# Will this change to a Trainium2 kernel pass its check?

The kernel runs 3 model parts in a row (internvit, dcn, santa) on the 8 cores of one Trainium2 chip. It is written with Tile and Bass and kept as a source tree under src/, which a build step joins into one file. The check builds it, runs it in the instruction-level simulator with the race detector on, and compares the outputs with a reference. The source before the change passes.

## The change

~~~diff
--- a/src/common/exchange.py
+++ b/src/common/exchange.py
@@ -38,10 +38,9 @@
         sem = self.next_sem()
         for arm, rank in arms(self.tc):
             to = Route(arm, 0)
-            if rank:
-                for out, mine in pieces(rank):
-                    self.cc.remote_dma(out, mine, remote_sem=sem, pid=to.pid, routing_id=to.routing_id, dma_engine_mask=to.engines)
-            else:
-                arrivals = [Route(arm, 0, sender).engines.bit_count() * len(list(pieces(sender))) for sender in range(1, CORES)]
+            for out, mine in pieces(rank):
+                self.cc.remote_dma(out, mine, remote_sem=sem, pid=to.pid, routing_id=to.routing_id, dma_engine_mask=to.engines)
+            if rank == 0:
+                arrivals = [Route(arm, 0, sender).engines.bit_count() * len(list(pieces(sender))) for sender in range(CORES)]
                 self.cc.wait_inc(sem, sum(arrivals), acquire=[whole])
 
--- a/src/common/rows.py
+++ b/src/common/rows.py
@@ -4,58 +4,36 @@
 from src.common.transpose import turn
 def blocks(n):
     return [slice(i, min(i + 32, n)) for i in range(0, n, 32)]
-class Rows:
-    def __init__(self, name, at, width):
-        self.name, self.width, self.at = name, width, slice(at, at + 64)
-    def landing(self, first, last):
-        return Buf(self.name, [P, CORES, self.width], BF16, first, last)
+class Far:
+    def __init__(self, name, rows, width, start=0):
+        self.name, self.rows, self.width, self.start, self.tensor = name, rows, width, start, None
+    def __call__(self, env):
+        if self.tensor is None:
+            self.tensor = env.nc.dram_tensor(f"{self.name}_far", [self.rows, self.width], BF16)
+        return self.tensor[:, :]
+    def store(self, env, out):
+        env.nc.sync.dma_start(out=out[self.start : self.start + self.rows, :], in_=self(env))
+class FarRows:
+    def __init__(self, far, width, cuts, rows=64, split=False, part=0, parts=1, at=0):
+        self.far, self.width, self.cuts, self.split, self.part, self.parts = far, width, cuts, split, part, parts
+        self.sides = (0, 1) if split and rows == 128 else (0,)
+        self.rows, self.at = rows, slice(at, at + rows)
     def own(self, first, last):
-        return Buf(f"{self.name}_own", [P, self.width], BF16, first, last)
+        return Buf(f"{self.far.name}_own", [P, self.width], BF16, first, last)
     def mine(self, env):
-        return env.sb[f"{self.name}_own"][self.at, :]
-    def whole(self, env):
-        return env.sb[self.name][self.at, :, :]
+        return env.sb[f"{self.far.name}_own"][self.at, :]
     def pieces(self, env, rank):
-        return [(env.sb[self.name][self.at, rank, :], self.mine(env))]
+        column = (rank % 2 * self.parts + self.part) * self.width if self.split else 0
+        for first, n, row in self.cuts:
+            for s in self.sides:
+                unit = rank if not self.split else rank // 2 * len(self.sides) + s
+                to, at = row - self.far.start + unit * n, 64 * s + first
+                yield self.far(env)[to : to + n, column : column + self.width], self.mine(env)[at : at + n]
     def turn(self, env, ring, src):
-        chunks = src.shape[1]
-        ps = ring.next([P, chunks, P], BF16)
-        for c in range(chunks):
+        ps = ring.next([P, self.width // P, P], BF16)
+        for c in range(self.width // P):
             turn(env, ps[self.at, c, :], src[:, c, :])
         return ps[self.at].rearrange("p c d -> p (c d)")
-    def store(self, env, out, piece, n, queues):
-        cols = out.rearrange("(q i) (h k f) -> k h i q f", i=n, h=2, k=2)[piece]
-        for i in blocks(n):
-            for h in (0, 1):
-                rows = env.sb[self.name][self.at.start + i.start : self.at.start + i.stop, h::2, :]
-                queues[h % len(queues)].dma_start(out=cols[h][i], in_=rows)
-class FarRows:
-    def __init__(self, name, width, cuts, start=0, split=False):
-        self.name, self.width, self.start, self.split, self.far = name, width, start, split, None
-        self.sides, self.cuts = (0, 1) if split else (0,), cuts
-        self.rows = 64 * len(self.sides)
-    def own(self, first, last):
-        return Buf(f"{self.name}_own", [self.rows, self.width], BF16, first, last)
-    def mine(self, env):
-        return env.sb[f"{self.name}_own"][:]
-    def whole(self, env):
-        if self.far is None:
-            self.far = env.nc.dram_tensor(f"{self.name}_far", [CORES * 64, self.width * len(self.sides)], BF16)
-        return self.far[:, :]
-    def pieces(self, env, rank):
-        cols = slice(rank % 2 * self.width, (rank % 2 + 1) * self.width) if self.split else slice(None)
-        for first, n, row in self.cuts:
-            for s in self.sides:
-                core = rank // 2 * 2 + s if self.split else rank
-                to, at = row - self.start + core * n, 64 * s + first
-                yield self.whole(env)[to : to + n, cols], self.mine(env)[at : at + n]
-    def turn(self, env, ring, src):
-        ps = ring.next([self.rows, self.width // P, P], BF16)
-        for c in range(self.width // P):
-            turn(env, ps[:, c, :], src[:, c, :])
-        return ps[:].rearrange("p c d -> p (c d)")
-    def store(self, env, out):
-        env.nc.sync.dma_start(out=out[self.start : self.start + CORES * 64, :], in_=self.whole(env))
 class PairedRows:
     def __init__(self, name, width):
         self.name, self.width = name, width
--- a/src/dcn/flow.py
+++ b/src/dcn/flow.py
@@ -2,6 +2,7 @@
 from src.dcn import first, rest
 from src.dcn.norm import Norm
 from src.internvit import back
+from src.santa import norm as santa
 from src.santa.config import MINE
 def columns(env):
     ring, sb = env.banks.ring("dcn"), env.sb
@@ -23,6 +24,8 @@
     results.send_second_half_of_y0(env)
     rest.cross1(env, ring, norm)
     deep = rest.deep3(env, ring, {0: [norm.statistics, norm.gain]})
+    results.store_far(env, "y0_1", env.outs[0], ["dcn_statsr"])
+    santa.prepare(env)
     norm.inverse(MINE)
     norm.scale(MINE)
     return norm, deep
--- a/src/results.py
+++ b/src/results.py
@@ -1,13 +1,15 @@
 from src.common.kinds import ENG
 from src.common.routes import arms
-from src.common.rows import FarRows, PairedRows, Rows
+from src.common.rows import Far, FarRows, PairedRows
 from src.common.tokens import CUTS
 from src.santa.config import PAIR
-Y0 = (PairedRows("y0_0", 1024), FarRows("y0_1", 1024, CUTS[1], 512))
-Y1, Y2 = FarRows("y1", 1024, CUTS[0], split=True), (Rows("y2", 0, 512), Rows("y2", 64, 512))
+FAR = {"y0_1": Far("y0_1", 512, 1024, 512), "y1": Far("y1", 512, 2048), "y2": Far("y2", 192, 2048)}
+Y0 = (PairedRows("y0_0", 1024), FarRows(FAR["y0_1"], 1024, CUTS[1]))
+Y1 = FarRows(FAR["y1"], 1024, CUTS[0], rows=128, split=True)
+Y2 = [FarRows(FAR["y2"], 512, [(0, PAIR, 0)], rows=PAIR, split=True, part=i, parts=2, at=64 * i) for i in (0, 1)]
 def buffers():
-    out = [Y0[0].landing("dcn_first", "sa_finish"), Y0[1].own("dcn_deep2", "sa_finish"), Y1.own("sa_norm", "sa_finish")]
-    return out + [Y2[0].landing("sa_norm", "sa_finish"), Y2[0].own("sa_norm", "sa_finish")]
+    out = [Y0[0].landing("dcn_first", "sa_finish"), Y0[1].own("dcn_deep2", "sa_finish")]
+    return out + [Y1.own("sa_norm", "sa_finish"), Y2[0].own("sa_norm", "sa_finish")]
 class FirstHalfOfY0:
     def __init__(self, env):
         self.env, self.ring, self.turned = env, env.banks.ring("y0_0"), []
@@ -20,9 +22,6 @@
         for _, rank in arms(self.env.tc, (ENG.SP,)):
             if rank == 0:
                 Y0[0].store(self.env, self.env.outs[0], CUTS[0], slice(slots[0], slots[-1] + 1))
-def clear_y2(env):
-    for yT in ("sa_yT0", "sa_yT1"):
-        env.nc.gpsimd.memset(env.sb[yT][:, :, PAIR:], 0.0)
 def send_y1(env):
     env.nc.scalar.copy(Y1.mine(env), Y1.turn(env, env.banks.ring("y1"), env.sb["dcn_y1"]))
     send(env, Y1)
@@ -30,22 +29,15 @@
     env.nc.scalar.copy(Y0[1].mine(env), Y0[1].turn(env, env.banks.ring("y0_1"), env.sb["iv_yT1"]))
     send(env, Y0[1])
 def send(env, rows):
-    env.exchange.send_to_zero(lambda rank: rows.pieces(env, rank), rows.whole(env))
-def store_far_rows(env):
+    env.exchange.send_to_zero(lambda rank: rows.pieces(env, rank), rows.far(env))
+def store_far(env, name, out, after=()):
     for _, rank in arms(env.tc, (ENG.SP,)):
         if rank == 0:
-            for rows, out in ((Y0[1], env.outs[0]), (Y1, env.outs[1])):
-                for to, mine in rows.pieces(env, 0):
-                    env.nc.sync.dma_start(out=to, in_=mine)
-                rows.store(env, out)
+            if after:
+                env.nc.sync.keepalive_nop([env.nc.sync.lower_ap(env.sb[n][:]) for n in after])
+            FAR[name].store(env, out)
 def send_y2(env, half):
     rows = Y2[half]
-    ps = rows.turn(env, env.banks.ring("y2"), env.sb[f"sa_yT{half}"])
-    env.nc.vector.tensor_copy(rows.mine(env), ps)
-    env.nc.vector.tensor_copy(rows.pieces(env, 0)[0][0], ps)
+    env.nc.vector.tensor_copy(rows.mine(env), rows.turn(env, env.banks.ring("y2"), env.sb[f"sa_yT{half}"]))
     send(env, rows)
-def store_y2(env):
-    for _, rank in arms(env.tc, (ENG.SP, ENG.Activation)):
-        for i, rows in enumerate(Y2 if rank == 0 else ()):
-            rows.store(env, env.outs[2], i, PAIR, (env.nc.sync, env.nc.scalar))
 
--- a/src/santa/finish.py
+++ b/src/santa/finish.py
@@ -9,7 +9,7 @@
         nc.tensor.matmul(ps[:, c, :], *bias, start=c == 0, stop=False)
     for r in range(8):
         nc.tensor.matmul(flat, env.consts.identity[:], sb[f"sa_recv{half}"][:, r, :], start=False, stop=r == 7)
-    out = sb[f"sa_yT{half}"][:, :, 0:PAIR].rearrange("p c (s t) -> p c s t", s=2)
+    out = sb[f"sa_yT{half}"][:].rearrange("p c (s t) -> p c s t", s=2)
     x = norm.tokens(env, slice(half * chunks, (half + 1) * chunks))
     nc.vector.tensor_add(out, ps[:].rearrange("p c (s t) -> p c s t", s=2), x)
 
--- a/src/santa/flow.py
+++ b/src/santa/flow.py
@@ -5,11 +5,10 @@
 from src.santa import finish, mlp, norm
 from src.santa.config import MINE, OTHERS
 def tokens(env, y0, dcn, deep):
-    norm.prepare(env)
     halves = [(slice(4 * g, 4 * g + 4), ps) for g, ps in enumerate(deep)]
     for chunks, ps in halves:
         dcn.join(MINE, chunks, ps)
-        norm.gain(env, chunks)
+    norm.gain(env)
     env.exchange.gather(env.sb["sa_hall"][:], env.sb["sa_x"][:], "R p c t -> S p R c t")
     env.stream.enter("sa_norm", depth=8, after=["sa_hall"])
     statistics = norm.Statistics(env, env.banks.ring("sa_small"))
@@ -30,7 +29,6 @@
         if i == 0:
             spread.combine()
     y0.store(range(4))
-    results.clear_y2(env)
     return spread
 def perceptron(env, spread):
     sb, banks = env.sb, env.banks.ids("sa_up")
@@ -41,7 +39,7 @@
     results.send_y1(env)
     first.finish()
     mlp.up(env, banks[3:] + banks[:3], range(3, 8))
-    results.store_far_rows(env)
+    results.store_far(env, "y1", env.outs[1])
     for half in (0, 1):
         mlp.down(env, half, env.banks.ids("sa_down"))
         env.exchange.scatter(sb[f"sa_recv{half}"][:], sb[f"sa_part{half}"][:].rearrange("p s n t -> p s (n t)"))
@@ -51,5 +49,5 @@
         finish.total(env, half, ring)
         results.send_y2(env, half)
         warm.keep(env, env.banks.ids("sa_warm")[0], 5 * (1 - half), sb["sa_wdown_0"][:, 0, 0:512])
-    results.store_y2(env)
+    results.store_far(env, "y2", env.outs[2])
 
--- a/src/santa/norm.py
+++ b/src/santa/norm.py
@@ -7,10 +7,10 @@
 def prepare(env):
     for i, name in enumerate(("g_m", "b_m")):
         env.nc.vector.tensor_copy(env.sb["sa_x"][:, :, PAIR + i], env.vectors.cols(f"santa_{name}"))
-def gain(env, chunks):
-    g = repeat(repeat(env.vectors.cols("santa_g_m")[:, chunks], 2, 2), 3, OWN)
-    out = env.sb["sa_x"][:, chunks, 0:PAIR].rearrange("p m (s t) -> p m s t", s=2)
-    env.nc.vector.tensor_mul(out, tokens(env, chunks), g)
+def gain(env):
+    g = repeat(repeat(env.vectors.cols("santa_g_m"), 2, 2), 3, OWN)
+    out = env.sb["sa_x"][:, :, 0:PAIR].rearrange("p m (s t) -> p m s t", s=2)
+    env.nc.vector.tensor_mul(out, tokens(env), g)
 class Statistics:
     def __init__(self, env, ring):
         self.env, self.nc, self.sb = env, env.nc, env.sb
--- a/src/santa/plan.py
+++ b/src/santa/plan.py
@@ -8,7 +8,7 @@
         out += [
             Buf(f"sa_part{half}", [128, 8, 4, 48], BF16, "sa_down", "sa_finish"),
             Buf(f"sa_recv{half}", [128, 8, 192], BF16, "sa_norm", "sa_finish"),
-            Buf(f"sa_yT{half}", [128, 4, 64], BF16, "sa_norm", "sa_finish"),
+            Buf(f"sa_yT{half}", [128, 4, 48], BF16, "sa_norm", "sa_finish"),
         ]
     return out + [
         Buf("sa_x", [128, 8, 50], BF16, "dcn_deep3", "sa_finish"),
--- a/src/schedule.py
+++ b/src/schedule.py
@@ -61,8 +61,8 @@
         back.second_half(env)
         y0 = dcn_flow.columns(env)
     env.order.mark("third left", env.exchange.left)
-    with meet([sb[n][:] for n in ("dcn_hid2s", "dcn_statsr", "sa_hall", "sa_statsr")] + [results.Y0[1].whole(env)], 5, "fourth"):
+    with meet([sb[n][:] for n in ("dcn_hid2s", "dcn_statsr", "sa_hall", "sa_statsr")] + [results.FAR["y0_1"](env)], 5, "fourth"):
         spread = sa_flow.tokens(env, y0, *dcn_flow.tokens(env))
-    with meet([sb[n][:] for n in ("sa_recv0", "sa_recv1", results.Y2[0].name)] + [results.Y1.whole(env)], 5, "fifth"):
+    with meet([sb[n][:] for n in ("sa_recv0", "sa_recv1")] + [results.FAR[n](env) for n in ("y1", "y2")], 5, "fifth"):
         sa_flow.perceptron(env, spread)
 
~~~

## Review

The diff rewrites send_to_zero in src/common/exchange.py so that rank 0 also sends to itself and waits for its own arrivals. How do next_sem and the wait in this file number the semaphores, and which queue issues remote_dma?

~~~text
$ cat -n src/common/exchange.py | sed -n '1,60p'
1	from contextlib import contextmanager
2	from src.common.rank import CORES, GROUP
3	from src.common.routes import Route, arms
4	class Exchange:
5	    def __init__(self, tc):
6	        self.tc, self.cc, self.left = tc, None, None
7	    @contextmanager
8	    def open(self, landing, transfers, stream):
9	        with self.tc.collective(replica_groups=GROUP, shared_outs=landing, sems=transfers + 1, stream=stream) as self.cc:
10	            self.used, self.sources, self.counted = 0, [], 0
11	            yield
12	            assert self.used == transfers, (self.used, transfers)
13	            if len(self.sources) > self.counted:
14	                self.leave()
15	    def leave(self):
16	        new, self.counted = self.sources[self.counted :], len(self.sources)
17	        inc = len(new) * self.tc.nc.gpsimd.remote_dma_broadcast_local_sem_inc
18	        self.left = self.cc.wait_inc(self.cc.sems[0], inc, acquire_for_writing=new, block_collective=True)
19	    def next_sem(self):
20	        self.used += 1
21	        return self.cc.sems[self.used]
22	    def _broadcast(self, out, mine, **form):
23	        sem = self.next_sem()
24	        inc = self.cc.remote_dma_broadcast_einops(out, mine, remote_sem=sem, local_sem=self.cc.sems[0], **form)
25	        self.sources.append(mine)
26	        self.cc.wait_inc(sem, inc, acquire=[out])
27	    def gather(self, out, mine, pattern="R p f -> S p R f"):
28	        self._broadcast(out, mine, repeat=pattern)
29	    def scatter(self, out, mine, pattern="R p S f -> S p R f"):
30	        self._broadcast(out, mine, rearrange=pattern)
31	    def swap(self, landing, mine, slots=False):
32	        sem = self.next_sem()
33	        for arm, rank in arms(self.tc):
34	            to, out = Route(arm, rank ^ 1), landing[:, rank % 2, :] if slots else landing
35	            self.cc.remote_dma(out, mine, remote_sem=sem, pid=to.pid, routing_id=to.routing_id, dma_engine_mask=to.engines)
36	            self.cc.wait_inc(sem, Route(arm, rank, rank ^ 1).engines.bit_count(), acquire=[landing])
37	    def send_to_zero(self, pieces, whole):
38	        sem = self.next_sem()
39	        for arm, rank in arms(self.tc):
40	            to = Route(arm, 0)
41	            if rank:
42	                for out, mine in pieces(rank):
43	                    self.cc.remote_dma(out, mine, remote_sem=sem, pid=to.pid, routing_id=to.routing_id, dma_engine_mask=to.engines)
44	            else:
45	                arrivals = [Route(arm, 0, sender).engines.bit_count() * len(list(pieces(sender))) for sender in range(1, CORES)]
46	                self.cc.wait_inc(sem, sum(arrivals), acquire=[whole])
~~~

These lines number one semaphore per call from next_sem, and the wait at line 46 sums engines.bit_count() of Route(arm, 0, sender) times len(list(pieces(sender))); the queue issuing remote_dma is not shown. With sender 0 now included, what do Route and arms, imported at line 3, give for a route from rank 0 to itself, and do the sent and expected counts agree?

~~~text
$ cat -n src/common/routes.py | sed -n '1,40p'
1	from concourse.libnrt import TRN2_NUM_CORES_PER_NODE, PhysicalAddress, get_dma_mask_from_physical, logical_to_physical_core_id
2	from src.common.kinds import ENG
3	from src.common.rank import CORES
4	ARMS = 4 * TRN2_NUM_CORES_PER_NODE
5	class Route:
6	    def __init__(self, arm, to, sender=None):
7	        first = arm.logical % TRN2_NUM_CORES_PER_NODE // CORES * CORES
8	        physical = [logical_to_physical_core_id(first + r, arm.node_id_4 & 1, trn_type="TRN2") for r in range(CORES)]
9	        self.pid, self.routing_id = PhysicalAddress.from_phys(physical[to]).pnc, arm.pa.rid
10	        self.engines = get_dma_mask_from_physical(physical[arm.logical % CORES if sender is None else sender], physical[to])
11	def arms(tc, engines=(ENG.Pool,)):
12	    for arm in tc.SwitchCoreId(list(engines), n=ARMS):
13	        yield arm, arm.logical % CORES
~~~

The mask for rank 0 to itself is get_dma_mask_from_physical(physical[0], physical[0]) on both sides (sender None resolves to the arm's own rank), so the counts agree; arms defaults to the Pool engine. Following the new self-send from exchange.py: how does the library implement remote_dma, wait_inc, get_dma_mask_from_physical and keepalive_nop, which the diff adds to src/results.py?

~~~text
$ grep -rnE 'def (remote_dma|wait_inc|get_dma_mask_from_physical|keepalive_nop|lower_ap|collective|dram_tensor)\b' lib/concourse
(library or docs, not printed)
~~~

The result places wait_inc at tile.py 727, remote_dma at tile.py 1108, the mask at libnrt.py 702 and keepalive_nop in bass_primitives_rust.pyi 177. Hazards open: the same-core mask, the wait of store_far, reads of own buffers, and order of writes by seven remote cores. What does wait_inc acquire in tile.py, and for which tiles does it give order?

~~~text
$ cat -n lib/concourse/tile.py | sed -n '727,806p'
(library or docs, not printed)
~~~

The docstring in tile.py 737-782 says that once acquire= names a buffer that peers wrote, the accesses which this core makes to it afterwards wait for the arrivals, and asks that the call follow the transfers which this core itself adds to the announced set; the new send_to_zero keeps that order. From tile.py 1108: does remote_dma permit a send to the issuing core, and what does it record for its source and destination?

~~~text
$ cat -n lib/concourse/tile.py | sed -n '1108,1187p'
(library or docs, not printed)
~~~

remote_dma requires its destination in shared_outs and releases its source by a DMA-complete semaphore that Tile assigns unless local_sem names one; the lines contain no refusal of a self-send, and they do not show how a read of the destination is tracked. From the libnrt.py 702 result: what mask does a core get for a route to itself, and is it non-empty with the count send_to_zero assumes?

~~~text
$ cat -n lib/concourse/libnrt.py | sed -n '696,760p'
(library or docs, not printed)
~~~

The mask function gives a same-core route to _dma_mask_for, from rid and se_id alone; its value is not shown, but sender and waiter use the same call. The larger hazard is store_far, new in src/dcn/flow.py, holding SP until dcn_statsr. From the Norm that this flow imports: where is dcn_statsr written, and what stands between that write and the keepalive_nop?

~~~text
$ cat -n src/dcn/norm.py | sed -n '1,75p'
1	from src.common import halves
2	from src.common.kinds import ACT, ALU, repeat
3	from src.common.tokens import OWN
4	from src.dcn.config import CHUNKS, EPS
5	MINE = CHUNKS // 2
6	FIRST = MINE // 2
7	def sides(ap):
8	    dims = " ".join("abc"[: len(ap.shape) - 2])
9	    return ap.rearrange(f"p {dims} (s t) -> p {dims} s t", t=OWN)
10	class Norm:
11	    def __init__(self, env, ring):
12	        self.env, self.nc, self.sb = env, env.nc, env.sb
13	        self.means, self.squares = ring.next([128, 2, 2 * OWN]), ring.next([128, 2 * OWN])
14	        self.c, self.sq = self.sb["dcn_c"], self.sb["dcn_sq"]
15	    def product(self, ps, chunks):
16	        z = self.sb["dcn_z"][:, : chunks.stop - chunks.start]
17	        self.nc.vector.tensor_mul(z, ps[:], self.sb["dcn_pair"][:, chunks].rearrange("p m s t -> p m (s t)"))
18	        return z
19	    def first(self, ps):
20	        z = self.product(ps, slice(0, FIRST))
21	        self.nc.vector.tensor_add(self.sb["dcn_x2"][:], z, self.sb["dcn_x1own"][:, :FIRST])
22	    def pivot(self):
23	        nc, sb, pivot, out = self.nc, self.sb, self.sb["dcn_pivot"], self.means[:, 0, :]
24	        for m in range(FIRST):
25	            nc.tensor.matmul(out, self.env.consts.mean[FIRST * 128][:], sb["dcn_x2"][:, m, :], start=m == 0, stop=m == FIRST - 1)
26	        nc.scalar.copy(pivot[:], out)
27	        nc.vector.tensor_sub(sb["dcn_x1p"][:], sb["dcn_x1own"][:, FIRST:], repeat(pivot[:], 1, MINE - FIRST))
28	    def rest(self, ps, chunks):
29	        z = self.product(ps, chunks)
30	        self.nc.vector.tensor_add(self.c[:, chunks], z, self.sb["dcn_x1p"][:, chunks.start - FIRST : chunks.stop - FIRST])
31	        self.square(chunks)
32	    def center_first(self):
33	        self.nc.vector.tensor_sub(self.c[:, :FIRST], self.sb["dcn_x2"][:], repeat(self.sb["dcn_pivot"][:], 1, FIRST))
34	        self.square(slice(0, FIRST))
35	    def square(self, chunks):
36	        self.nc.scalar.activation(self.sq[:, chunks], self.c[:, chunks], ACT.Square)
37	    def statistics(self):
38	        nc, sb, weights = self.nc, self.sb, self.env.consts.mean[MINE * 128][:]
39	        mean, stats, ss = self.means[:, 1, :], sb["dcn_stats"], sb["dcn_ss"]
40	        for m in range(FIRST, MINE):
41	            if m == FIRST + 2:
42	                self._squares(range(0, m), weights)
43	            nc.tensor.matmul(mean, weights, self.c[:, m, :], start=m == FIRST, stop=m == MINE - 1)
44	        self._squares(range(FIRST + 2, MINE), weights)
45	        nc.vector.tensor_add(stats[:, 0, :], mean, sb["dcn_pivot"][:])
46	        nc.scalar.activation(ss[:], mean, ACT.Square)
47	        nc.vector.tensor_sub(stats[:, 1, :], self.squares[:], ss[:])
48	        self.env.exchange.swap(sb["dcn_statsr"][:], stats[:])
49	    def _squares(self, chunks, weights):
50	        for m in chunks:
51	            self.nc.tensor.matmul(self.squares[:], weights, self.sq[:, m, :], start=m == 0, stop=m == MINE - 1)
52	    def gain(self):
53	        g = self.env.vectors.spread("dcn_g_n", 2 * OWN)
54	        self.nc.vector.tensor_mul(self.c[:], self.c[:], g)
55	    def inverse(self, tokens):
56	        view = lambda name: sides(self.sb[name][:])
57	        mine, other, scratch = (view(n)[:, :, :, tokens] for n in ("dcn_stats", "dcn_statsr", "dcn_scratch"))
58	        total, pivot = view("dcn_total")[:, :, tokens], view("dcn_pivot")[:, :, tokens]
59	        halves.combine(self.env, view("dcn_inv")[:, :, tokens], total, scratch, mine, other, EPS)
60	        self.nc.vector.scalar_tensor_tensor(total, total, 0.5, pivot, ALU.mult, ALU.subtract)
61	    def scale(self, tokens):
62	        mean, inv = (sides(self.sb[f"dcn_{n}"][:])[:, :, tokens] for n in ("total", "inv"))
63	        c, t, u = (sides(self.sb[f"dcn_{n}"][:])[:, :, :, tokens] for n in "ctu")
64	        g = repeat(repeat(self.env.vectors.cols("dcn_g_n"), 2, 2), 3, len(range(OWN)[tokens]))
65	        self.nc.vector.tensor_mul(u, repeat(mean, 1, MINE), g)
66	        self.nc.vector.tensor_sub(t, c, u)
67	        self.nc.vector.tensor_mul(u, t, repeat(inv, 1, MINE))
68	    def join(self, tokens, chunks, deep):
69	        u, y1 = (sides(self.sb[name][:])[:, chunks, :, tokens] for name in ("dcn_u", "dcn_y1"))
70	        self.nc.vector.tensor_add(y1, u, sides(deep[:])[:, :, :, tokens])
~~~

dcn_statsr is filled by the swap at src/dcn/norm.py line 48, whose wait is at exchange.py line 36, and statistics is handed to rest.deep3 before store_far, so the nop comes behind it in program order. The env.stream.enter call in the diff's context lines leads to the stream source: which queue carries its loads, and can the SP arm with the nop stand ahead of a load that the statistics need?

~~~text
$ cat -n src/common/stream.py | sed -n '1,75p'
1	from collections import Counter
2	from src.common.arena import Buf
3	from src.common.kinds import BF16
4	RING = 8
5	class Weight:
6	    def __init__(self, name, w, need, last, per=1, early="load", folded=None):
7	        self.name, self.w, self.per = name, w, per
8	        self.k, self.n = w.shape
9	        self.early, self.need, self.last, self.folded = early, need, last, folded
10	    def buffers(self):
11	        n, shape, whole = self.k // 128 // self.per, [128, self.per, self.n], (self.last, self.need)
12	        ends = [(self.folded, self.folded) if self.folded and 2 * i >= n else whole for i in range(n)]
13	        return [Buf(f"{self.name}_{i}", shape, BF16, None, *ends[i], self.early) for i in range(n)]
14	    def loads(self):
15	        rows = 128 * self.per
16	        for i in range(self.k // rows):
17	            yield f"{self.name}_{i}", self.w[i * rows : (i + 1) * rows, :].rearrange("(c p) n -> p c n", p=128)
18	class Stream:
19	    def __init__(self, env):
20	        self.env = env
21	        self.sems = [env.tc.alloc_semaphore(f"stream{i}") for i in range(RING)]
22	        self.turn = 0
23	        self.waiting, self.per = [], {}
24	    def add(self, first, weights):
25	        self.per = {w.name: w.per for w in weights}
26	        self.waiting = first + [load for w in weights for load in w.loads()]
27	    def chunk(self, name, c):
28	        per = self.per[name]
29	        return self.env.sb[f"{name}_{c // per}"][:, c % per, :]
30	    def enter(self, stage, depth=1, behind=None, after=(), upto=None):
31	        plan, names = self.env.sb.plan, [name for name, _ in self.waiting]
32	        n = next((i for i, name in enumerate(names) if name == upto or plan.at[plan.born[name]] > plan.at[stage]), len(names))
33	        now, self.waiting = self.waiting[:n], self.waiting[n:]
34	        if now:
35	            self.issue([(self.env.sb[name][:], src) for name, src in now], depth, behind, [self.env.sb[n][:] for n in after], f"stream_{now[0][0]}")
36	    def issue(self, loads, depth, behind, after, name):
37	        nc, counts, flying, done = self.env.nc, Counter(), [], {}
38	        with self.env.tc.tile_critical(name=name, done=done) as section:
39	            if behind:
40	                self.env.order.hold(section, behind)
41	            if after:
42	                nc.sync.keepalive_nop([nc.sync.lower_ap(ap) for ap in after])
43	            for out, src in loads:
44	                if len(flying) >= depth:
45	                    nc.sync.wait_ge(*flying[-depth])
46	                sem = self.sems[self.turn % RING]
47	                self.turn += 1
48	                counts[sem.num] += 16
49	                flying.append((sem, counts[sem.num]))
50	                nc.sync.dma_start(out=out, in_=src).then_inc(sem, 16)
51	                done[flying[-1]] = [out, *after]
52	                after = []
~~~

The stream loads run on SP in a tile_critical, and a load waits for an earlier one once depth loads are in flight (lines 44-45); a nop in front of them on SP delays them, and its own dependencies precede it in the trace. Two y2 waits now acquire the same whole tensor, and the self-route mask remains unread. From _dma_mask_for, named in libnrt.py, and from wait_inc's two announcements on one buffer: what do these lines state?

~~~text
$ grep -rnE 'def _dma_mask_for|dma_engine_mask.*(zero|empty|same|own core|own engines)|[Ss]elf-send|send to (itself|its own core)|same buffer.*(acquire|wait_inc)|acquire.*(same buffer|overlap|twice|second|both)|MAX_SEM|SEM(APHORE)?_MAX|(announce|arrival)s?.*(same buffer|overlap|one buffer|earlier wait)' lib/concourse
(library or docs, not printed)
~~~

The grep points to _dma_mask_for at libnrt.py 690 but states nothing of the mask or of two announcements on one buffer; the latter stays open. The diff makes gain call tokens(env) without chunks and makes src/dcn/flow.py import src.santa.norm. From that hunk in src/santa/norm.py: does tokens have a default, what does it read, and do the imports form a cycle?

~~~text
$ cat -n src/santa/norm.py | sed -n '1,50p'
1	from src.common import halves
2	from src.common.kinds import repeat
3	from src.dcn.norm import sides
4	from src.santa.config import EPS, HALF, MINE, OWN, PAIR
5	def tokens(env, chunks=slice(None)):
6	    return sides(env.sb["dcn_y1"][:])[:, chunks, :, MINE]
7	def prepare(env):
8	    for i, name in enumerate(("g_m", "b_m")):
9	        env.nc.vector.tensor_copy(env.sb["sa_x"][:, :, PAIR + i], env.vectors.cols(f"santa_{name}"))
10	def gain(env, chunks):
11	    g = repeat(repeat(env.vectors.cols("santa_g_m")[:, chunks], 2, 2), 3, OWN)
12	    out = env.sb["sa_x"][:, chunks, 0:PAIR].rearrange("p m (s t) -> p m s t", s=2)
13	    env.nc.vector.tensor_mul(out, tokens(env, chunks), g)
14	class Statistics:
15	    def __init__(self, env, ring):
16	        self.env, self.nc, self.sb = env, env.nc, env.sb
17	        self.means, self.squares = (ring.next([128, 2, OWN]) for _ in range(2))
18	        self.weights = env.consts.mean[HALF * 128][:]
19	    def mean(self):
20	        x, c, sq = tokens(self.env), self.sb["sa_c"][:], self.sb["sa_sq"][:]
21	        for m in range(HALF):
22	            self.nc.tensor.matmul(self.means[:], self.weights, x[:, m], start=m == 0, stop=m == HALF - 1)
23	        self.nc.vector.tensor_sub(c.rearrange("p m (s t) -> p m s t", s=2), x, repeat(self.means[:], 1, HALF))
24	        self.nc.vector.tensor_mul(sq, c, c)
25	    def variance(self):
26	        stats = self.sb["sa_stats"]
27	        for m in range(HALF):
28	            out = self.squares[:].rearrange("p s t -> p (s t)")
29	            self.nc.tensor.matmul(out, self.weights, self.sb["sa_sq"][:, m, :], start=m == 0, stop=m == HALF - 1)
30	        for i, ps in enumerate((self.means, self.squares)):
31	            self.nc.scalar.copy(stats[:, i, :], ps[0:1].rearrange("p s t -> p (s t)"))
32	    def send(self):
33	        self.env.exchange.gather(self.sb["sa_statsr"][:], self.sb["sa_stats"][:], "R p k t -> S p R k t")
34	class Spread:
35	    def __init__(self, env):
36	        self.env, self.nc, self.sb = env, env.nc, env.sb
37	        self.rows, self.parts = self.sb["sa_rows"], self.sb["sa_rows_parts"]
38	    def combine(self):
39	        mine, other = (self.sb["sa_statsr"][:, h::2].rearrange("p q k t -> p k q t") for h in (0, 1))
40	        halves.combine(self.env, self.rows[:, 0], self.rows[:, 1], self.sb["sa_scratch"][:], mine, other, EPS)
41	        high, low = self.parts[:, 0], self.parts[:, 1]
42	        self.nc.vector.tensor_copy(high, self.rows[:])
43	        self.nc.vector.tensor_sub(low, self.rows[:], high)
44	    def spread(self, ring):
45	        ps = ring.next([128, 2, 4, PAIR])
46	        for i in (0, 1):
47	            rhs = self.parts[:, i].rearrange("p k q t -> p (k q t)")
48	            self.nc.tensor.matmul(ps[:].rearrange("p k q t -> p (k q t)"), self.env.consts.ones[:], rhs, start=i == 0, stop=i == 1)
49	        self.nc.vector.tensor_copy(self.sb["sa_inv"][:], ps[:, 0])
50	        self.nc.vector.tensor_copy(self.sb["sa_total"][:], ps[:, 1])
~~~

tokens defaults to the whole slice at src/santa/norm.py line 5, so gain(env) is well formed, and line 3's import from src.dcn.norm does not lead to src/dcn/flow.py in these lines. From the earlier grep result, _dma_mask_for is at libnrt.py 690: is the mask of a core's route to itself non-empty, and does anything there refuse it?

~~~text
$ cat -n lib/concourse/libnrt.py | sed -n '636,700p'
(library or docs, not printed)
~~~

The mask depends on rid and se_id, and the trn2 branch (lines 681-686) has physical cores p and p^1 as siblings of one se, so the self mask equals a sibling's mask; its number is not printed. From the names the diff removes or moves: does src/ still use a removed name, and where are dcn_statsr, sa_x, sa_yT, y0_1 and the stream stages set?

~~~text
$ grep -rnE 'clear_y2|store_y2|store_far|import.*\bRows\b|dcn_statsr|"sa_x"|sa_yT|stream\.enter|^CUTS|nc\.sync\.|second_half_of_y0|norm\.(prepare|gain)|deep3\(|\.whole\(|^PAIR|^MINE' src
src/internvit/front.py:67:        env.stream.enter("iv_attend0", depth=8, after=["iv_mixr0"], upto="dcn_wd3_7")
src/internvit/front.py:69:        env.stream.enter("iv_up0", depth=8, after=["iv_h2all0", "iv_mixr1"], upto="sa_wup_7")
src/schedule.py:41:    env.stream.enter("load", depth=8, upto="dcn_wc1_15")
src/schedule.py:64:    with meet([sb[n][:] for n in ("dcn_hid2s", "dcn_statsr", "sa_hall", "sa_statsr")] + [results.Y0[1].whole(env)], 5, "fourth"):
src/schedule.py:66:    with meet([sb[n][:] for n in ("sa_recv0", "sa_recv1", results.Y2[0].name)] + [results.Y1.whole(env)], 5, "fifth"):
src/dcn/norm.py:5:MINE = CHUNKS // 2
src/dcn/norm.py:48:        self.env.exchange.swap(sb["dcn_statsr"][:], stats[:])
src/dcn/norm.py:57:        mine, other, scratch = (view(n)[:, :, :, tokens] for n in ("dcn_stats", "dcn_statsr", "dcn_scratch"))
src/dcn/config.py:5:PAIRED = {"dcn_w_c1": 1, "dcn_b_c1": 0, "dcn_w_d2": 1, "dcn_b_d2": 0, "dcn_w_d3": 1, "dcn_b_d3": 0, "dcn_g_n": 0, "dcn_b_n": 0}
src/dcn/flow.py:21:    env.stream.enter("dcn_deep2", depth=8, behind="third left", upto="sa_wdown_3")
src/dcn/flow.py:23:    results.send_second_half_of_y0(env)
src/dcn/flow.py:25:    deep = rest.deep3(env, ring, {0: [norm.statistics, norm.gain]})
src/dcn/plan.py:23:        Buf("dcn_statsr", [128, 2, 128], F32, "dcn_deep2", "sa_norm"),
src/dcn/rest.py:4:PAIR = 2 * OWN
src/dcn/rest.py:35:def deep3(env, ring, between):
src/common/tokens.py:2:CUTS = {0: ((0, 48, 0), (48, 16, 384)), 1: ((0, 64, 512),)}
src/common/stream.py:42:                nc.sync.keepalive_nop([nc.sync.lower_ap(ap) for ap in after])
src/common/stream.py:45:                    nc.sync.wait_ge(*flying[-depth])
src/common/stream.py:50:                nc.sync.dma_start(out=out, in_=src).then_inc(sem, 16)
src/common/rows.py:51:                yield self.whole(env)[to : to + n, cols], self.mine(env)[at : at + n]
src/common/rows.py:58:        env.nc.sync.dma_start(out=out[self.start : self.start + CORES * 64, :], in_=self.whole(env))
src/common/rows.py:77:                    env.nc.sync.dma_start(out=to[d][i, slots], in_=env.sb[self.name][at + i.start : at + i.stop, slots, :])
src/results.py:3:from src.common.rows import FarRows, PairedRows, Rows
src/results.py:23:def clear_y2(env):
src/results.py:24:    for yT in ("sa_yT0", "sa_yT1"):
src/results.py:29:def send_second_half_of_y0(env):
src/results.py:33:    env.exchange.send_to_zero(lambda rank: rows.pieces(env, rank), rows.whole(env))
src/results.py:34:def store_far_rows(env):
src/results.py:39:                    env.nc.sync.dma_start(out=to, in_=mine)
src/results.py:43:    ps = rows.turn(env, env.banks.ring("y2"), env.sb[f"sa_yT{half}"])
src/results.py:47:def store_y2(env):
src/santa/norm.py:9:        env.nc.vector.tensor_copy(env.sb["sa_x"][:, :, PAIR + i], env.vectors.cols(f"santa_{name}"))
src/santa/norm.py:12:    out = env.sb["sa_x"][:, chunks, 0:PAIR].rearrange("p m (s t) -> p m s t", s=2)
src/santa/config.py:3:PAIR = 2 * OWN
src/santa/config.py:5:MINE = slice(1, 48, 2)
src/santa/config.py:11:PAIRED = {"santa_g_m": 0, "santa_b_m": 0, "santa_b_down": 0}
src/santa/flow.py:8:    norm.prepare(env)
src/santa/flow.py:12:        norm.gain(env, chunks)
src/santa/flow.py:13:    env.exchange.gather(env.sb["sa_hall"][:], env.sb["sa_x"][:], "R p c t -> S p R c t")
src/santa/flow.py:14:    env.stream.enter("sa_norm", depth=8, after=["sa_hall"])
(46 lines in all)
~~~

The grep shows the removed names in src/results.py and places that the diff edits, though 6 of 46 lines are not printed. It gives dcn_statsr life from dcn_deep2 to sa_norm (src/dcn/plan.py 23) and CUTS of 48, 16 and 64 rows. Left open are two y2 waits on one tensor and the mask's number. Does the changed kernel pass the check?

## Verdict

1. The change lets rank 0 send to itself, lands y2 in DRAM, stores y0_1 earlier on SP, and merges gain. 2. Counts: each call takes its own semaphore (exchange.py 19-21). Sender and waiter form the mask from the same two physical cores (routes.py 10), and the new sum includes rank 0. The mask reads rid and se_id (libnrt.py 694), so a self-route has the mask of an SE sibling; its number was not read. 3. Rank 0's rows were copied locally before; now the wait acquires them with the other arrivals, and by tile.py 739-741 this core's later reads of an acquired buffer that peers wrote wait for the arrivals. 4. SP: the nop waits for the swap at src/dcn/norm.py 48. The dcn_deep2 loads are traced before it (src/dcn/flow.py 21), the sa_norm loads after (src/santa/flow.py 14); the swap needs no later load, so no cycle was found. dcn_statsr lives until sa_norm. 5. Layout: y2 has 4 * 48 = 192 rows, with column (rank % 2 * 2 + part) * 512, matching the old (h k f) order. CUTS of 48 and 16 rows keep y1's placement. The 48-column sa_yT needs no cleared padding. 6. gain(env) is valid because tokens defaults to slice(None). 7. The weightiest risk is open: both y2 waits acquire one whole tensor, where the old halves were disjoint. The store likely waits for both, but the tracker was not read. Likely result: the kernel passes.

Forecast: passes.

## The check

~~~text
tile_stack_internvit_dcn_santa.py: 51 modules, 1656 lines
Relative error of output 0 in the simulator: 3.244e-03
Relative error of output 1 in the simulator: 5.148e-03
Relative error of output 2 in the simulator: 5.715e-03
1 passed
~~~

## What the pass rests on

The check passed with relative errors of 3.244e-03, 5.148e-03 and 5.715e-03, so the kernel passes, though the output does not show why. The sum in send_to_zero in src/common/exchange.py counts the self-send's own arrivals. What is the exact text of the changed send and count lines, from which a count without rank 0's own arrivals can be made?

~~~text
$ cat -n src/common/exchange.py | sed -n '36,47p'
36	            self.cc.wait_inc(sem, Route(arm, rank, rank ^ 1).engines.bit_count(), acquire=[landing])
37	    def send_to_zero(self, pieces, whole):
38	        sem = self.next_sem()
39	        for arm, rank in arms(self.tc):
40	            to = Route(arm, 0)
41	            for out, mine in pieces(rank):
42	                self.cc.remote_dma(out, mine, remote_sem=sem, pid=to.pid, routing_id=to.routing_id, dma_engine_mask=to.engines)
43	            if rank == 0:
44	                arrivals = [Route(arm, 0, sender).engines.bit_count() * len(list(pieces(sender))) for sender in range(CORES)]
45	                self.cc.wait_inc(sem, sum(arrivals), acquire=[whole])
~~~

Lines 41-45 show rank 0 in the send loop and range(CORES) in the arrival count at line 44; the wait at line 45 rests on that sum. The patch returns the count to the seven other senders while rank 0 still sends to itself. Does the check fail, and with which message?

Line 44 of src/common/exchange.py makes rank 0's wait expect its own arrivals as well as those of the seven others. With the sum short by one sender, the wait can be met while a piece is still in flight, and different subsets of increments on that semaphore can satisfy it. A store of a landing can then read before all rows are in. The race detector should likely report a SemaphoreRace, since eight senders' increments compete for a wait that counts seven senders' increments.

~~~diff
--- a/src/common/exchange.py
+++ b/src/common/exchange.py
@@ -41,6 +41,6 @@
             for out, mine in pieces(rank):
                 self.cc.remote_dma(out, mine, remote_sem=sem, pid=to.pid, routing_id=to.routing_id, dma_engine_mask=to.engines)
             if rank == 0:
-                arrivals = [Route(arm, 0, sender).engines.bit_count() * len(list(pieces(sender))) for sender in range(CORES)]
+                arrivals = [Route(arm, 0, sender).engines.bit_count() * len(list(pieces(sender))) for sender in range(1, CORES)]
                 self.cc.wait_inc(sem, sum(arrivals), acquire=[whole])
 
~~~

The kernel builds, then the run on core 0 (worker 1) likely stops with a SemaphoreRace on the semaphore of a send_to_zero call, most likely the y0_1 one.

~~~text
tile_stack_internvit_dcn_santa.py: 51 modules, 1656 lines
E   concourse.bass_interp.WorkerRaceCondition: Worker process crashed during simulation: 1 (exit code 1)
E   Worker 1 raised bass_rust.RaceCondition: Multi-core race on y0_1_far: prior op issued by core 0, current op issued by core 2 (detected on core 0)
E   WRITE(y0_1_far) without proper synchronization with prior op READ(y0_1_far) that updates DMAHW0_88 to 32, but this WRITE only waited on DMAHW0_88 >= 16. The prior op is SDMA packets on HWDGE queue of SP (qSPDynamicHW) engines 0,1,2,3,4,5,6,7,8,9,10,11,12,13,14,15 (#86 on engine 0).
E   Prior Instruction I-4771 :  SP DMACopy wait:S[DMAHW0_88]>=16 out=[dt.bfloat16@out_0_set+524288:[[32768, 16], [1, 32768]]] in=[dt.bfloat16@y0_1_far_set:[[32768, 16], [1, 32768]]] queue=qSPDynamicHW mode=Copy oob_is_err=True cce_op=AluOpType.bypass single_packet=False ant_dge_precooked=False  update:S[DMAHW0_88]+=16 layer=timed_kernel
E   Current Instruction I-2914 :  PL RemoteDMAHostgenTriggerAnt wait:S[monotonic_252]>=R[Pool_monotonic_252_cnt] out=[dt.bfloat16@y0_1_far_set+131072:[[1, 1], [1, 65536]]] in=[dt.bfloat16@y0_1_own_2895_set:[[1024, 64], [1, 1024]]] local_sem_update=SyncUpdate(sync_type='semaphore', id=142, ant_name='DMAHOSTGEN1_88', update_mode='sem-add-imm', update_value=16, update_reg=None) dma_engine_masks=[65535] alu_ops=[0] n_srcs=[1] n_dsts=[1] dst_core_ids=[4] dst_routing_ids=[0] dst_write_sems=[119] dst_write_sem_names=['collective_6_88'] src_core_ids=[256] src_read_sems=[256] src_read_sem_names=['']  layer=timed_kernel
E   Prior READ AP: PhysicalAccessPattern(ap=[[32768, 16], [1, 32768]], offset=0, dtype=dt.bfloat16, dynamic_ap_info=None, memref='y0_1_far', memsetref='y0_1_far_set', shape_register=None, bass_ap=None)
E   Current WRITE AP: PhysicalAccessPattern(ap=[[1, 1], [1, 65536]], offset=131072, dtype=dt.bfloat16, dynamic_ap_info=None, memref='y0_1_far', memsetref='y0_1_far_set', shape_register=None, bass_ap=None)
E   Shadow view of prior READ:1574
E   Shadow view of current WRITE:1676
E   Prior Instruction Traceback:
E     File "test_sim_stack_internvit_dcn_santa.py", line 1161, in test_tile_stack_internvit_dcn_santa
E       _rtest()
E     File "test_sim_stack_internvit_dcn_santa.py", line 867, in test_tile_stack_internvit_dcn_santa
E       _ret = tile_stack_internvit_dcn_santa_kernel(tc, ins, outs)
E     File "src/main.py:17, in tile_stack_internvit_dcn_santa_kernel
E       schedule__run(tc, ins, outs)
E     File "src/schedule.py:37, in schedule__run
E       schedule__layers(env)
E     File "src/schedule.py:65, in schedule__layers
E       spread = santa_flow__tokens(env, y0, *dcn_flow__tokens(env))
E     File "src/dcn/flow.py:27, in dcn_flow__tokens
E       results__store_far(env, "y0_1", env.outs[0], ["dcn_statsr"])
E     File "src/results.py:38, in results__store_far
E       results__FAR[name].store(env, out)
E     File "src/common/rows.py:15, in store
E       env.nc.sync.dma_start(out=out[self.start : self.start + self.rows, :], in_=self(env))
E   Current Instruction Traceback:
E     File "test_sim_stack_internvit_dcn_santa.py", line 1161, in test_tile_stack_internvit_dcn_santa
E       _rtest()
E     File "test_sim_stack_internvit_dcn_santa.py", line 867, in test_tile_stack_internvit_dcn_santa
E       _ret = tile_stack_internvit_dcn_santa_kernel(tc, ins, outs)
E     File "src/main.py:17, in tile_stack_internvit_dcn_santa_kernel
E       schedule__run(tc, ins, outs)
E     File "src/schedule.py:37, in schedule__run
E       schedule__layers(env)
E     File "src/schedule.py:65, in schedule__layers
E       spread = santa_flow__tokens(env, y0, *dcn_flow__tokens(env))
E     File "src/dcn/flow.py:24, in dcn_flow__tokens
E       results__send_second_half_of_y0(env)
E     File "src/results.py:30, in results__send_second_half_of_y0
...
E     File "src/common/exchange.py:42, in send_to_zero
E       self.cc.remote_dma(out, mine, remote_sem=sem, pid=to.pid, routing_id=to.routing_id, dma_engine_mask=to.engines)
E     File "concourse/tile.py", line 1128, in remote_dma
1 failed
~~~

## Why

In `send_to_zero` (`src/common/exchange.py`) rank 0 now also sends its own rows by `remote_dma`, and line 44 sums the arrivals over `range(CORES)`, so the count of the wait matches all eight senders. With the sum cut to `range(1, CORES)` and rank 0 still sending, the run failed: the SP store's read of `y0_1_far` on core 0 raced with core 2's write. That bears out the count for `y0_1`; the runs do not isolate `y1`, the two `y2` waits on one tensor, or the `dcn_statsr` nop.

The verdict was right; the try slipped in expecting a SemaphoreRace, where the detector raised RaceCondition on `y0_1_far`.

In both passing versions the count in `send_to_zero` matched the ranks that sent; the version that left rank 0 out of the count while it still sent failed.

Read before the verdict: src/common/exchange.py:1-60, src/common/routes.py:1-40, lib/concourse/tile.py:727-806, lib/concourse/tile.py:1108-1187, lib/concourse/libnrt.py:696-760, src/dcn/norm.py:1-75, src/common/stream.py:1-75, src/santa/norm.py:1-50, lib/concourse/libnrt.py:636-700.
